# Will this change to a Trainium2 kernel pass its check?

The kernel runs 3 model parts in a row (tinystar, lstm, stablelm) on the 8 cores of one Trainium2 chip. It is written with Tile and Bass and kept as a source tree under src/, which a build step joins into one file. The check builds it, runs it in the instruction-level simulator with the race detector on, and compares the outputs with a reference. The source before the change passes.

## The change

~~~diff
--- a/src/duet.py
+++ b/src/duet.py
@@ -61,17 +61,14 @@
                 self.exchange.gather(sl.x[:], ls.first[:])
             if n == 3:
                 norm.power(lanes, c, sl)
-            if n == 5:
-                lanes.nc.gpsimd.memset(sl.qx[:], 0.0)
         with Section(lanes, "last_rows") as s:
             self.keys.turn(s, 32 - self.keys.next)
             self.stream.pump(s, 1)
             self.project(3)(s)
-        for px in sl.px:
-            lanes.nc.gpsimd.memset(px[:], 0.0)
         send_outputs()
         with Section(lanes, "decode") as s:
             d = attend.Decode(s, arena, c, sl)
+            d.prepare()
             for g in range(4):
                 d.scores(g)
             for g in range(4):
--- a/src/schedule.py
+++ b/src/schedule.py
@@ -38,11 +38,13 @@
     buffers = [*(t[:] for t in (*ts.kvall, *ls.xt, *ls.state, sl.x, sl.mixall, sl.y2all)), y0all[:, :, :], y1all[:, :, :]]
     vectors = lanes.dma("sl_vectors")
     with Exchange(tc, SENDS, buffers) as exchange:
-        tinystar.run(lanes, arena, c, ts, stream, exchange, ins)
-        with Section(lanes, "sl_small") as s:
-            stablelm_load.small(s, ins, sl, vectors)
-        with Section(lanes, "sl_columns") as s:
-            stablelm_load.columns(s, arena, c, sl, 4)
+        def between():
+            with Section(lanes, "sl_small") as s:
+                stablelm_load.small(s, ins, sl, vectors)
+        def before_last():
+            with Section(lanes, "sl_columns") as s:
+                stablelm_load.columns(s, arena, c, sl, 4)
+        tinystar.run(lanes, arena, c, ts, stream, exchange, ins, between, before_last)
         def send_outputs():
             exchange.gather(y0all[:, :, :], ls.y0[:])
             exchange.gather(y1all[:, :, :], ls.y1[:].rearrange("b s u -> b (s u)"))
--- a/src/stablelm/attend.py
+++ b/src/stablelm/attend.py
@@ -5,6 +5,11 @@
     def __init__(self, s, arena, c, p):
         self.s, self.nc, self.arena, self.c, self.p = s, s.lanes.nc, arena, c, p
         self.scored, self.turned, self.weighed, self.spreads, self.mixed, self.taken = ({} for _ in range(6))
+    def prepare(self):
+        s, p = self.s, self.p
+        for px in p.px:
+            s.dve.mark(self.nc.vector.memset(px[:], 0.0))
+        s.done(s.dve, *p.px)
     def scores(self, g):
         s, nc, p = self.s, self.nc, self.p
         ps = self.arena.bank(g)
--- a/src/stablelm/heads.py
+++ b/src/stablelm/heads.py
@@ -73,6 +73,7 @@
     return k
 def spread(s, arena, c, p, ready):
     nc = s.lanes.nc
+    n = s.dve.mark(nc.vector.memset(p.qx[:], 0.0))
     s.pe.wait(s.act, ready)
     for u, (lane, do) in enumerate(((s.dve, nc.vector.tensor_copy), (s.act, nc.scalar.copy))):
         ps = arena.bank16(6 + u)
@@ -81,6 +82,7 @@
             last = nc.tensor.transpose(ps[:, i * P:(i + 1) * P], p.qd[:, 2 * u + i, :], c.ident[:])
         k = s.pe.mark(last)
         lane.wait(s.pe, k)
+        lane.wait(s.dve, n)
         src = ps[:, 0:2 * P].rearrange("p (h b) -> p h b", b=BATCH)
         out = p.qx[:].rearrange("p b (h s) -> p s h b", s=2)
         for t in range(2):
--- a/src/stablelm/load.py
+++ b/src/stablelm/load.py
@@ -3,13 +3,12 @@
 from src.common.types import P, Alu
 from src.stablelm.config import BATCH, CHUNK, E, GROUPS, KT, OWN, PER
 def small(s, ins, p, lane):
-    act = s.lanes.nc.scalar
     for n, name in enumerate(("stablelm_g_a", "stablelm_b_a")):
-        s.load(lane, p.rows[n * KT:(n + 1) * KT, :], ins[name].rearrange("(r p) -> r p", p=P), engine=act)
+        s.load(lane, p.rows[n * KT:(n + 1) * KT, :], ins[name].rearrange("(r p) -> r p", p=P))
     for n, name in enumerate(("stablelm_b_q", "stablelm_b_k", "stablelm_b_v")):
-        s.load(lane, p.bias[:, n * OWN:(n + 1) * OWN], ins[name].rearrange("(o n) -> o n", o=1), engine=act)
+        s.load(lane, p.bias[:, n * OWN:(n + 1) * OWN], ins[name].rearrange("(o n) -> o n", o=1))
     for n, name in enumerate(("stablelm_cos", "stablelm_cos", "stablelm_sin", "stablelm_sin")):
-        s.load(lane, p.cs16[:, n, :], ins[name][0:1, :].partition_broadcast(P).rearrange("p o n -> p (o n)"), engine=act)
+        s.load(lane, p.cs16[:, n, :], ins[name][0:1, :].partition_broadcast(P).rearrange("p o n -> p (o n)"))
     s.done(lane, p.rows, p.bias, p.cs16)
 def columns(s, arena, c, p, bank):
     nc, n = s.lanes.nc, 2 * KT
--- a/src/tinystar/attend.py
+++ b/src/tinystar/attend.py
@@ -68,7 +68,8 @@
         s.pe.wait(s.act, self.keyed)
         s.pe.wait(s.dve, self.based[g])
         nc.tensor.matmul(ps, lhsT=p.kt[:, j, :], rhs=p.qt[:, g, first:], start=True, stop=False)
-        self.turned[g, j] = s.pe.mark(nc.tensor.matmul(ps[:, 0:P], lhsT=self.c.ident[:], rhs=p.maskt[:, j % 2, :], start=False, stop=True))
+        mask = p.maskt[:, j % 2].rearrange("p m n -> p (m n)")[:, 0:512 - first]
+        self.turned[g, j] = s.pe.mark(nc.tensor.matmul(ps, lhsT=self.c.ident[:], rhs=mask, start=False, stop=True))
         self.chunks.append(None)
     def weigh(self, g, j):
         s, p, n = self.s, self.p, 8 * g + j
--- a/src/tinystar/layers.py
+++ b/src/tinystar/layers.py
@@ -1,6 +1,6 @@
 from src.tinystar import attend, ffn, project, start
 from src.tinystar.config import E, LAYERS
-def run(lanes, arena, c, p, stream, exchange, ins):
+def run(lanes, arena, c, p, stream, exchange, ins, between, before_last):
     gap, vectors = start.run(lanes, arena, c, p, stream, ins)
     for l in range(LAYERS):
         project.run(lanes, arena, c, p, l)
@@ -11,5 +11,8 @@
         if l == 0:
             start.second_vectors(lanes, arena, c, p)
             lanes.nc.gpsimd.memset(p.qt[E:E + 1, :, :], 0.0)
+            between()
+        else:
+            before_last()
         ffn.run(lanes, arena, c, p, l, stream, ((1, 6), (1, 10))[l])
 
--- a/src/tinystar/load.py
+++ b/src/tinystar/load.py
@@ -9,8 +9,7 @@
     view = lambda name: ins[name][l, :, :].rearrange("(p k) n -> p k n", k=KT)
     return Load(p.wkv[l], (p.wkv[l][:, :, 0:E], view("tinystar_w_k")), (p.wkv[l][:, :, E:P], view("tinystar_w_v")))
 def vectors(s, ins, p, l, lane):
-    act = s.lanes.nc.scalar
-    load = lambda out, in_: s.load(lane, out, in_, engine=act)
+    load = lambda out, in_: s.load(lane, out, in_, engine=None if l else s.lanes.nc.scalar)
     for at, name in ((G_A, "g_a"), (B_A, "b_a"), (G_M, "g_m"), (B_M, "b_m")):
         load(p.vec16[l][:, at:at + KT], ins["tinystar_" + name][l, :].rearrange("(p k) -> p k", k=KT))
     load(p.vec16[l][:, B_UP:B_Q].rearrange("p (b k) -> p b k", k=KT), ins["tinystar_b_up"][l, :].rearrange("(b p k) -> p b k", p=P, k=KT))
--- a/src/tinystar/plan.py
+++ b/src/tinystar/plan.py
@@ -30,7 +30,7 @@
         self.hid = act.take("ts_hid", [P, FFN // P, P], BF16)
         const = arena.region("const", skip=2048)
         self.mask = const.take("ts_mask", [P, 2 * P], BF16)
-        self.maskt = const.take("ts_maskt", [P, 2, P], BF16)
+        self.maskt = const.take("ts_maskt", [P, 2, 4, P], BF16)
         self.rows = [const.take(f"ts_rows{l}", [1, 2 * D], BF16) for l in range(LAYERS)]
         self.vrows = [const.take(f"ts_vrows{l}", [VECTORS - B_Q, P], BF16) for l in range(LAYERS)]
         self.vec16 = [const.take(f"ts_vec16{l}", [P, B_Q], BF16) for l in range(LAYERS)]
--- a/src/tinystar/start.py
+++ b/src/tinystar/start.py
@@ -3,10 +3,11 @@
 from src.common.types import F32, P, Alu
 from src.tinystar import load
 from src.tinystar.config import E, EPS, HALF, LAYERS, NEG, ROWS
-def constants(nc, p, gap):
+def gaps(nc, gap):
     for g in range(P // ROWS):
         nc.gpsimd.iota(gap[ROWS * g:ROWS * (g + 1), :], [[-128, 2], [-1, 8], [-8, 16]], base=0, channel_multiplier=8,
                        allow_small_or_imprecise_dtypes=True)
+def rows_beyond(nc, p):
     nc.gpsimd.memset(p.qt[E:P, :, :], 0.0)
     nc.gpsimd.memset(p.kt[E:P, :, :], 0.0)
     nc.gpsimd.memset(p.kt[E:E + 1, :, :], 1.0)
@@ -22,13 +23,15 @@
         last = nc.tensor.transpose(ps[:, j * P:(j + 1) * P], p.mask[:, j * P:(j + 1) * P], c.ident[:])
     n = s.pe.mark(last)
     s.act.wait(s.pe, n)
-    s.act.mark(nc.scalar.copy(p.maskt[:].rearrange("p j n -> p (j n)"), ps))
-    s.done(s.dve, gap, p.mask, c.core)
+    s.act.mark(nc.scalar.copy(p.maskt[:, :, 0, :], ps.rearrange("p (j n) -> p j n", n=P)))
+    s.dve.mark(nc.vector.memset(p.maskt[:, :, 1:4, :], 0.0))
+    s.done(s.dve, gap, p.mask, p.maskt, c.core)
     s.done(s.act, p.maskt, arena.pairs[3])
     s.done(s.pe, arena.pairs[3])
 def run(lanes, arena, c, p, stream, ins):
     nc = lanes.nc
     gap = arena.region("act", skip=36 * 1024).take("gap", [P, 2 * P], F32)
+    gaps(nc, gap)
     tokens, vectors = lanes.dma("tokens"), [lanes.dma(f"vectors{l}") for l in range(LAYERS)]
     with Section(lanes, "start") as s:
         load.first(s, ins, c, p, tokens)
@@ -45,7 +48,7 @@
         s.done(s.dve, arena.pairs[2])
     return gap, vectors
 def later(lanes, arena, c, p, ins, gap, vectors):
-    constants(lanes.nc, p, gap)
+    rows_beyond(lanes.nc, p)
     with Section(lanes, "masks") as s:
         masks(s, arena, c, p, gap)
         load.vectors(s, ins, p, 1, vectors[1])
~~~

## Review

The change moves sections inside tinystar.run and widens ts_maskt. What does src/schedule.py order before and after the moved sections?

~~~text
$ cat -n src/schedule.py | sed -n '1,54p'
1	from src.common.arena import Arena
2	from src.common.consts import Consts
3	from src.common.exchange import Exchange
4	from src.common.order import Lanes, Section
5	from src.common.stream import Stream
6	from src.common.types import BF16, P
7	from src.duet import Duet
8	from src.lstm import load as lstm_load
9	from src.lstm.config import SEQS, STEPS
10	from src.lstm.plan import Plan as LstmPlan
11	from src.stablelm import load as stablelm_load
12	from src.stablelm.keys import Keys
13	from src.stablelm.plan import Plan as StablelmPlan
14	from src.tinystar import layers as tinystar
15	from src.tinystar import load as tinystar_load
16	from src.tinystar.config import D
17	from src.tinystar.plan import Plan as TinystarPlan
18	SENDS = 2 + STEPS + STEPS + 1 + 2 + 2 + 1
19	def all_loads(ins, c, ts, ls, sl):
20	    first, second = tinystar_load.loads(ins, ts, 0), tinystar_load.loads(ins, ts, 1)
21	    keys = stablelm_load.cache(sl.keys, ins["stablelm_k_past"])
22	    values = stablelm_load.cache(sl.values, ins["stablelm_v_past"])
23	    w_q, w_k, w_v, w_o = stablelm_load.weights(ins, sl)
24	    slots = ts.slots.tensors
25	    w_back, w_in, h0a, h0b, c0, *rest = lstm_load.loads(ins, c, ls)
26	    start = [w_v.over(slots[6]), w_in.over(slots[0]), w_back.over(slots[1]), h0a.over(slots[0]), h0b.over(slots[1]), c0.over(slots[6]), *rest]
27	    return [*first, *second[:3], *keys[:2], *second[3:9], w_q, w_k, *second[9:], *start, *keys[2:], *values, w_o]
28	def run(tc, ins, outs):
29	    nc = tc.nc
30	    arena, lanes = Arena(nc), Lanes(tc)
31	    ts, ls, sl = TinystarPlan(arena), LstmPlan(arena), StablelmPlan(arena)
32	    y0all = nc.dram_tensor("y0all", [P, 8, D], BF16)
33	    y1all = nc.dram_tensor("y1all", [SEQS, 8, STEPS * P], BF16)
34	    c = Consts(lanes, arena)
35	    stream = Stream(lanes)
36	    stream.add(all_loads(ins, c, ts, ls, sl))
37	    keys = Keys(lanes, arena, c, sl)
38	    buffers = [*(t[:] for t in (*ts.kvall, *ls.xt, *ls.state, sl.x, sl.mixall, sl.y2all)), y0all[:, :, :], y1all[:, :, :]]
39	    vectors = lanes.dma("sl_vectors")
40	    with Exchange(tc, SENDS, buffers) as exchange:
41	        tinystar.run(lanes, arena, c, ts, stream, exchange, ins)
42	        with Section(lanes, "sl_small") as s:
43	            stablelm_load.small(s, ins, sl, vectors)
44	        with Section(lanes, "sl_columns") as s:
45	            stablelm_load.columns(s, arena, c, sl, 4)
46	        def send_outputs():
47	            exchange.gather(y0all[:, :, :], ls.y0[:])
48	            exchange.gather(y1all[:, :, :], ls.y1[:].rearrange("b s u -> b (s u)"))
49	            nc.sync.dma_start(out=outs[0].rearrange("(i c) d -> i c d", c=8), in_=y0all[:, :, :])
50	            for n in range(STEPS):
51	                rows = outs[1][n * SEQS:(n + 1) * SEQS, :].rearrange("b (r u) -> b r u", u=P)
52	                nc.sync.dma_start(out=rows, in_=y1all[:, :, n * P:(n + 1) * P])
53	        Duet(lanes, arena, c, ls, sl, keys, stream, exchange).run(ts.x, send_outputs)
54	    nc.sync.dma_start(out=outs[2][:, :], in_=sl.y2all[:].rearrange("b r n -> b (r n)"))
~~~

Who else may share bytes with the widened ts_maskt turns on placement. What offsets does src/tinystar/plan.py give ts_maskt and its followers in const?

~~~text
$ cat -n src/tinystar/plan.py | sed -n '1,39p'
1	from src.common.stream import Slots
2	from src.common.types import BF16, F32, P
3	from src.tinystar.config import B_Q, D, E, FFN, GROUPS, JT, KT, LAYERS, VECTORS
4	class Plan:
5	    def __init__(self, arena):
6	        act = arena.region("act")
7	        self.x = [act.take(f"ts_x{h}", [P, D // 2], F32) for h in range(2)]
8	        self.kvall = [act.take("ts_kvall0", [P, 8, P], BF16)]
9	        self.wkv = [act.take("ts_wkv0", [P, KT, P], BF16)]
10	        act = arena.region("act", skip=12 * 1024)
11	        self.kvall.append(act.take("ts_kvall1", [P, 8, P], BF16))
12	        self.wkv.append(act.take("ts_wkv1", [P, KT, P], BF16))
13	        self.xn = act.take("ts_xn", [P, D], BF16)
14	        self.ht = act.take("ts_ht", [P, KT, P], BF16)
15	        self.qt = act.take("ts_qt", [P, GROUPS, 512], BF16)
16	        self.kt = act.take("ts_kt", [P, JT, P], BF16)
17	        self.kv = act.take("ts_kv", [P, P], BF16)
18	        self.vrow = act.take("ts_vrow", [P, JT, P], BF16)
19	        self.vt = act.take("ts_vt", [P, JT, E], BF16)
20	        self.st = act.take("ts_st", [P, 2, 6], F32)
21	        self.mv = act.take("ts_mv", [P, 2], F32)
22	        self.rstd = act.take("ts_rstd", [P, 1], F32)
23	        self.top = act.take("ts_top", [P, 12], BF16)
24	        self.pt = [act.take(f"ts_pt{i}", [P, 512], BF16) for i in range(4)]
25	        self.ones = act.take("ts_ones", [P, E], BF16)
26	        self.inv = act.take("ts_inv", [P, 4], F32)
27	        self.diag = act.take("ts_diag", [P, 4, P], BF16)
28	        self.wide = act.take("ts_wide", [E, 512], F32)
29	        self.mix = act.take("ts_mix", [P, KT, P], BF16)
30	        self.hid = act.take("ts_hid", [P, FFN // P, P], BF16)
31	        const = arena.region("const", skip=2048)
32	        self.mask = const.take("ts_mask", [P, 2 * P], BF16)
33	        self.maskt = const.take("ts_maskt", [P, 2, P], BF16)
34	        self.rows = [const.take(f"ts_rows{l}", [1, 2 * D], BF16) for l in range(LAYERS)]
35	        self.vrows = [const.take(f"ts_vrows{l}", [VECTORS - B_Q, P], BF16) for l in range(LAYERS)]
36	        self.vec16 = [const.take(f"ts_vec16{l}", [P, B_Q], BF16) for l in range(LAYERS)]
37	        self.vec = [const.take(f"ts_vec{l}", [P, VECTORS], F32) for l in range(LAYERS)]
38	        ring = arena.region("ring")
39	        self.slots = Slots([ring.take(f"ts_w{i}", [P, 6, D], BF16) for i in range(7)])
~~~

The tinystar part of the const region starts after a skip of 2048 bytes; other plans may overlap. What bytes do the tiles of src/lstm/plan.py take?

~~~text
$ cat -n src/lstm/plan.py | sed -n '1,30p'
1	from src.common.types import BF16, F32, P
2	from src.lstm.config import FT, HID, KT, PER, SEQS, STEPS
3	class Plan:
4	    def __init__(self, arena):
5	        early = arena.region("act", skip=3072)
6	        self.xt = [early.take(f"ls_xt{n}", [P, 8, FT * PER], BF16) for n in range(STEPS)]
7	        act = arena.region("act", skip=12 * 1024)
8	        self.state = [act.take(f"ls_state{i}", [P, 2, KT, SEQS], BF16) for i in range(4)]
9	        self.h0t = act.take("ls_h0t", [P, KT, SEQS], BF16)
10	        self.xs = [act.take(f"ls_xs{i}", [P, 2, FT, SEQS], BF16) for i in range(4)]
11	        self.xown = act.take("ls_xown", [P, STEPS, SEQS], BF16)
12	        self.send = [act.take(f"ls_send{i}", [P, SEQS], BF16) for i in range(2)]
13	        self.cell = [act.take(f"ls_cell{i}", [P, SEQS], F32) for i in range(2)]
14	        self.gate = act.take("ls_gate", [P, 4, SEQS], F32)
15	        self.prod = act.take("ls_prod", [P, 2, SEQS], F32)
16	        self.xsend = act.take("ls_xsend", [P, STEPS, FT, PER], BF16)
17	        self.yt = act.take("ls_yt", [P, 2, SEQS], BF16)
18	        self.y1 = act.take("ls_y1", [SEQS, STEPS, P], BF16)
19	        self.y0 = arena.region("act", skip=46080).take("y0", [P, FT * P], BF16)
20	        const = arena.region("const", skip=11 * 1024)
21	        self.w_own = const.take("ls_w_own", [P, KT, P], BF16)
22	        self.b_in = const.take("ls_b_in", [1, 4 * P], BF16)
23	        self.b_own = const.take("ls_b_own", [P, 1], F32)
24	        self.w_in = arena.region("ring").take("ls_w_in", [P, KT, 4 * P], BF16)
25	        self.w_back = arena.region("ring", skip=9 * 1024).take("ls_w_back", [P, KT, 4 * P], BF16)
26	        self.h0 = [arena.region("ring", skip=(8 + 9 * i) * 1024).take(f"ls_h0{i}", [SEQS, HID // 2], BF16) for i in range(2)]
27	        late = arena.region("ring", skip=62 * 1024)
28	        self.c0 = late.take("ls_c0", [SEQS, P], BF16)
29	        self.b_row = late.take("ls_b_row", [1, P], BF16)
30	        self.first = late.take("ls_first", [P, P], BF16)
~~~

The new prepare call clears the px tiles in the decode section. Who reads and writes px and which waits order them in src/stablelm/attend.py?

~~~text
$ cat -n src/stablelm/attend.py | sed -n '1,80p'
1	from src.common.types import P, Act, Alu, Axis
2	from src.stablelm.config import CHUNK, E, GROUPS, HEADS, OWN, PER, SCALE
3	from src.stablelm.heads import regroup
4	class Decode:
5	    def __init__(self, s, arena, c, p):
6	        self.s, self.nc, self.arena, self.c, self.p = s, s.lanes.nc, arena, c, p
7	        self.scored, self.turned, self.weighed, self.spreads, self.mixed, self.taken = ({} for _ in range(6))
8	    def scores(self, g):
9	        s, nc, p = self.s, self.nc, self.p
10	        ps = self.arena.bank(g)
11	        for b in range(g * PER, (g + 1) * PER):
12	            keys = p.keys[b // CHUNK]
13	            for pair in range(2):
14	                at = (2 * (b % PER) + pair) * 8
15	                last = nc.tensor.matmul(ps[:, at:at + 8], lhsT=keys[:, b % CHUNK, pair * P:(pair + 1) * P], rhs=p.qx[:, b, :],
16	                                        start=at == 0, stop=at == 504, skip_group_check=True)
17	        self.scored[g] = s.pe.mark(last)
18	        s.done(s.pe, p.qx, self.arena.pairs[g // 2], *p.keys[2 * g:2 * g + 2])
19	    def rows(self, g):
20	        s, nc, p = self.s, self.nc, self.p
21	        s.dve.wait(s.pe, self.scored[g])
22	        src = self.arena.bank(g).rearrange("p (b r h s) -> p h r s b", r=2, h=HEADS, s=2)
23	        out = p.turned[:, g, :].rearrange("p (r s k) -> p r s k", r=2, s=2)
24	        for h in range(HEADS):
25	            rows = slice(h * PER, (h + 1) * PER)
26	            s.dve.mark(nc.vector.transpose(out[rows], src[rows, h]))
27	        s.done(s.dve, self.arena.pairs[g // 2])
28	    def top(self, g):
29	        s, nc, p = self.s, self.nc, self.p
30	        base = p.stat[:, 1, g:g + 1]
31	        s.dve.wait_self()
32	        s.dve.mark(nc.vector.reduce_max(base, p.turned[:, g, :], axis=Axis.X))
33	        s.dve.wait_self()
34	        self.turned[g] = s.dve.mark(nc.vector.tensor_scalar(base, base, p.stat[:, 0, g:g + 1], -SCALE, Alu.max, Alu.mult))
35	    def weigh(self, g):
36	        s, nc, p = self.s, self.nc, self.p
37	        col = lambda i: p.stat[:, i, g:g + 1]
38	        s.act.wait(s.dve, self.turned[g])
39	        s.act.mark(nc.scalar.activation(p.weights[:, g, :], p.turned[:, g, :], Act.Exp, bias=col(1), scale=SCALE, accum_out=col(3)))
40	        self.weighed[g] = s.act.mark(nc.scalar.activation(col(2), col(0), Act.Exp, bias=col(1), scale=SCALE))
41	    def spread(self, g):
42	        s, nc, p = self.s, self.nc, self.p
43	        col = lambda i: p.stat[:, i, g:g + 1]
44	        s.dve.wait(s.act, self.weighed[g])
45	        s.dve.mark(nc.vector.tensor_tensor(col(4), col(3), col(2), Alu.add))
46	        s.dve.wait_self()
47	        s.dve.mark(nc.vector.reciprocal(col(4), col(4)))
48	        s.dve.wait_self()
49	        s.dve.mark(nc.vector.tensor_scalar(p.weights[:, g, :], p.weights[:, g, :], col(4), None, Alu.mult))
50	        s.dve.mark(nc.vector.tensor_tensor(col(5), col(2), col(4), Alu.mult))
51	        s.dve.wait_self()
52	        src = p.weights[:, g, :].rearrange("p (r s k) -> p r s k", r=2, s=2)
53	        out = p.px[g][:].rearrange("p b r (h s) -> p h r s b", s=2)
54	        for h in range(HEADS):
55	            rows = slice(h * PER, (h + 1) * PER)
56	            self.spreads[g] = s.dve.mark(nc.vector.transpose(out[rows, h], src[rows]))
57	        s.done(s.act, p.turned, p.stat, p.weights)
58	        s.done(s.dve, p.turned, p.stat, p.weights, p.px[g])
59	    def mix(self, g):
60	        s, nc, p = self.s, self.nc, self.p
61	        s.claim(s.pe, 4 + g)
62	        s.pe.wait(s.dve, self.spreads[g])
63	        ps = self.arena.bank(4 + g)[:, 0:8 * PER]
64	        for b in range(g * PER, (g + 1) * PER):
65	            values, at = p.values[b // CHUNK], b % PER * 8
66	            s.arrived(s.pe, values)
67	            for pair in range(2):
68	                last = nc.tensor.matmul(ps[:, at:at + 8], lhsT=values[:, b % CHUNK, pair * P:(pair + 1) * P], rhs=p.px[g][:, b % PER, pair, :],
69	                                        start=at == 0 and pair == 0, stop=b % PER == PER - 1 and pair == 1, skip_group_check=True)
70	        n = s.pe.mark(last)
71	        src = ps.rearrange("p (b h s) -> p s h b", h=HEADS, s=2)
72	        counts = []
73	        for t, (lane, do) in enumerate(((s.act, nc.scalar.copy), (s.dve, nc.vector.tensor_copy))):
74	            lane.wait(s.pe, n)
75	            rows = slice(t * E, (t + 1) * E)
76	            counts.append((lane, lane.mark(do(p.m1[rows, :, g * PER:(g + 1) * PER], src[rows, t]))))
77	            s.done(lane, p.m1, self.arena.pairs[2 + g // 2])
78	        self.taken[g] = counts
79	        s.done(s.pe, p.px[g], self.arena.pairs[2 + g // 2], *p.values[2 * g:2 * g + 2])
80	    def new_weights(self, half):
~~~

The lines read show ts_maskt widening from 512 to 2048 bytes, which moves ts_rows to ts_vec up by 1536 while ls_w_own starts at 11264 (lstm/plan.py line 20). What are the constants that fix these ends?

~~~text
$ grep -rnE = src/tinystar/config.py
1:LAYERS = 2
2:TOKENS, D, HEADS, E, FFN = 1024, 768, 12, 64, 3072
3:KT = D // 128
4:EPS = 1e-5
5:SCALE = 0.125
6:NEG = -1e30
7:JT = 8
8:HALF = D // 2
9:GROUPS, PER = 3, 4
10:ROWS = 32
11:G_A, B_A, G_M, B_M, B_UP, B_Q, B_KV = 0, 6, 12, 18, 24, 48, 60
12:VECTORS = 61
~~~

With B_Q 48, VECTORS 61 and D 768, ts_vec160 moves to 11264 to 11360, ts_vec161 to 11456, ts_vec0 to 11712 and ts_vec1 to 11968, into ls_w_own; old end was 10432. Other hazards may lie in the clearing of qx and px. When does the load order in src/lstm/load.py place w_own?

~~~text
$ cat -n src/lstm/load.py | sed -n '1,18p'
1	import concourse.bass as bass
2	from src.common.stream import Load
3	from src.common.types import P
4	from src.lstm.config import GATES, HID
5	def gate_columns(pid, w, src):
6	    view = src.rearrange("(k p) (g c u) -> p g c k u", p=P, g=4, c=8)
7	    return Load(w, *((w[:, :, q * P:(q + 1) * P], view[:, g, bass.ds(pid, 1), :, :].rearrange("p c k u -> p (c k) u")) for q, g in enumerate(GATES)))
8	def own(pid, view):
9	    return view[:, bass.ds(pid, 1)]
10	def loads(ins, c, p):
11	    bias = ins["lstm_b_in"].rearrange("(o g c u) -> o g c u", o=1, g=4, c=8)
12	    b_in = Load(p.b_in, *((p.b_in[:, q * P:(q + 1) * P], bias[:, g, bass.ds(c.pid, 1), :].rearrange("o c u -> o (c u)")) for q, g in enumerate(GATES)))
13	    c0 = own(c.pid, ins["lstm_c0"].rearrange("b (c u) -> b c u", c=8)).rearrange("b c u -> b (c u)")
14	    b_row = own(c.pid, ins["lstm_b_o"].rearrange("(o c n) -> o c n", o=1, c=8)).rearrange("o c n -> o (c n)")
15	    w_own = own(c.pid, ins["lstm_w_o"].rearrange("(k p) (c u) -> p c k u", p=P, c=8)).rearrange("p c k u -> p (c k) u")
16	    h0 = [Load(t, (t[:], ins["lstm_h0"][:, i * HID // 2:(i + 1) * HID // 2])) for i, t in enumerate(p.h0)]
17	    return [gate_columns(c.pid, p.w_back, ins["lstm_w_back"]), gate_columns(c.pid, p.w_in, ins["lstm_w_in"]), *h0, Load(p.c0, (p.c0[:], c0)),
18	            Load(p.b_row, (p.b_row[:], b_row)), b_in, Load(p.w_own, (p.w_own[:], w_own))]
~~~

w_own is the last LSTM load (lstm/load.py line 18), queued after the second Tinystar layer in schedule.py line 27, with no over(...) partner in line 26. How does src/common/stream.py issue loads, and what orders a load against earlier users of the same bytes?

~~~text
$ cat -n src/common/stream.py | sed -n '1,42p'
1	RING = 10
2	class Load:
3	    def __init__(self, tensor, *copies):
4	        self.tensor, self.copies, self.names = tensor, copies, [tensor.name]
5	    def over(self, *tensors):
6	        self.names += [t.name for t in tensors]
7	        return self
8	class Slots:
9	    def __init__(self, tensors):
10	        self.tensors, self.put, self.got = tensors, 0, 0
11	    def free(self, s, *tensors):
12	        s.done(s.pe, *tensors)
13	        for t in tensors:
14	            s.give(t.name, s.pe)
15	    def load(self, view):
16	        self.put += 1
17	        t = self.tensors[(self.put - 1) % len(self.tensors)]
18	        return Load(t, (t[:], view))
19	    def halves(self, low, high):
20	        load = self.load(low)
21	        half = load.tensor.shape[0] // 2
22	        return Load(load.tensor, (load.tensor[0:half], low), (load.tensor[half:], high))
23	    def take(self):
24	        self.got += 1
25	        return self.tensors[(self.got - 1) % len(self.tensors)]
26	class Stream:
27	    def __init__(self, lanes):
28	        self.lanes = lanes
29	        self.rings = [lanes.dma(f"ring{i}") for i in range(RING)]
30	        self.loads, self.sent = [], 0
31	    def add(self, loads):
32	        self.loads += loads
33	    def pump(self, s, n=1):
34	        for load in self.loads[self.sent:self.sent + n]:
35	            lane = self.rings[self.sent % RING]
36	            s.sp.wait(lane, lane.n)
37	            s.claim(s.sp, *load.names)
38	            for out, in_ in load.copies:
39	                s.load(lane, out, in_)
40	            s.done(lane, load.tensor)
41	            s.arrivals[load.tensor.name] = (lane, lane.n)
42	            self.sent += 1
~~~

stream.py line 37 claims only credits of the load's own names. Whether it shares a section with readers of ts_vec1 turns on position. How many loads precede it, as listed in src/tinystar/load.py?

~~~text
$ cat -n src/tinystar/load.py | sed -n '1,46p'
1	import concourse.bass as bass
2	from src.common.stream import Load
3	from src.common.types import P, Alu
4	from src.tinystar.config import B_A, B_KV, B_M, B_Q, B_UP, D, E, G_A, G_M, HEADS, KT, SCALE
5	def first(s, ins, c, p, lane):
6	    view = ins["tinystar_x"].rearrange("(i c) d -> i c d", c=8)[:, bass.ds(c.pid, 1), :]
7	    return s.load(lane, p.xn[:], view.rearrange("i c d -> i (c d)"), p.xn)
8	def key_value_weights(ins, p, l):
9	    view = lambda name: ins[name][l, :, :].rearrange("(p k) n -> p k n", k=KT)
10	    return Load(p.wkv[l], (p.wkv[l][:, :, 0:E], view("tinystar_w_k")), (p.wkv[l][:, :, E:P], view("tinystar_w_v")))
11	def vectors(s, ins, p, l, lane):
12	    act = s.lanes.nc.scalar
13	    load = lambda out, in_: s.load(lane, out, in_, engine=act)
14	    for at, name in ((G_A, "g_a"), (B_A, "b_a"), (G_M, "g_m"), (B_M, "b_m")):
15	        load(p.vec16[l][:, at:at + KT], ins["tinystar_" + name][l, :].rearrange("(p k) -> p k", k=KT))
16	    load(p.vec16[l][:, B_UP:B_Q].rearrange("p (b k) -> p b k", k=KT), ins["tinystar_b_up"][l, :].rearrange("(b p k) -> p b k", p=P, k=KT))
17	    heads = ins["tinystar_b_q"][l, :].rearrange("(h e) -> h e", e=E)
18	    for h, name in enumerate(("b_k", "b_v")):
19	        cols = slice(h * E, (h + 1) * E)
20	        load(p.vrows[l][0:HEADS, cols], heads)
21	        load(p.vrows[l][HEADS:HEADS + 1, cols], ins["tinystar_" + name][l:l + 1, :])
22	    for h, name in enumerate(("b_o", "b_down")):
23	        load(p.rows[l][0:1, h * D:(h + 1) * D], ins["tinystar_" + name][l:l + 1, :])
24	    s.done(lane, p.vrows[l], p.rows[l], p.vec16[l])
25	def vector_columns(s, arena, c, p, l, bank, lane):
26	    nc = s.lanes.nc
27	    n = HEADS + 1
28	    ps = arena.bank16(bank)[:, 0:n]
29	    s.pe.wait(lane, lane.n)
30	    k = s.pe.mark(nc.tensor.transpose(ps, p.vrows[l][:], c.ident[0:n, 0:n]))
31	    s.done(s.pe, p.vrows[l])
32	    s.dve.wait(lane, lane.n)
33	    s.dve.mark(nc.vector.tensor_copy(p.vec[l][:, 0:B_Q], p.vec16[l][:]))
34	    s.dve.wait(s.pe, k)
35	    s.dve.mark(nc.vector.tensor_scalar(p.vec[l][:, B_Q:B_KV], ps[:, 0:HEADS], SCALE, None, Alu.mult))
36	    s.dve.mark(nc.vector.tensor_copy(p.vec[l][:, B_KV:B_KV + 1], ps[:, HEADS:n]))
37	    s.done(s.dve, p.vec[l], p.vec16[l])
38	def blocks(ins, p, l):
39	    view = lambda name: ins[name][l, :, :].rearrange("(p k) n -> p k n", k=KT)
40	    up = view("tinystar_w_up")
41	    down = ins["tinystar_w_down"][l, :, :].rearrange("(b p k) n -> b p k n", p=P, k=KT)
42	    w_o = ins["tinystar_w_o"][l, :, :].rearrange("(u k e) n -> u e k n", u=2, e=E)
43	    loads = [p.slots.load(view("tinystar_w_q")), p.slots.halves(w_o[0], w_o[1])]
44	    return loads + [p.slots.load(up[:, :, b * D:(b + 1) * D]) for b in range(4)] + [p.slots.load(down[b]) for b in range(4)]
45	def loads(ins, p, l):
46	    return [key_value_weights(ins, p, l), *blocks(ins, p, l)]
~~~

schedule.py line 27 and load.py lines 43 to 46 give 11 loads per layer, so w_own stands at 11 + 3 + 2 + 6 + 2 + 2 + 9 = 35. Where are the pumps that may reach load 35?

~~~text
$ grep -rnE 'pump\(|pump|free\(|vec\[|\.rows\[|vrows' src
src/duet.py:12:    def pump(self, n):
src/duet.py:13:        return lambda s: self.stream.pump(s, n)
src/duet.py:42:            (self.second_drive, self.own_inputs(0), self.turn(2), self.by_step(2), self.by_step(3), self.pump(1)),
src/duet.py:43:            (self.own_inputs(1), self.drive(1, range(4)), self.turn(2), self.pump(2)),
src/duet.py:44:            (self.project(0), self.first_rows, self.turn(2), self.by_step(4), self.pump(1)),
src/duet.py:45:            (self.by_step(5), self.own_inputs(2), self.drive(2, range(4)), self.statistics, self.turn(2), self.pump(1)),
src/duet.py:46:            (self.turned, self.by_step(6), self.turn(2), self.pump(1)),
src/duet.py:47:            (self.by_step(7), self.own_inputs(3), self.drive(3, range(4)), self.qkv(0), self.pump(1)),
src/duet.py:48:            (self.qkv(1), self.project(1), self.turn(1), self.pump(2)),
src/duet.py:49:            (self.spread, self.project(2), self.turn(2), self.pump(2)),
src/duet.py:56:            self.stream.pump(s, 3)
src/duet.py:68:            self.stream.pump(s, 1)
src/tinystar/start.py:35:        stream.pump(s, 2)
src/tinystar/project.py:6:    vec = p.vec[l]
src/tinystar/project.py:16:            out = norm.scale(s, lane, p.ht[:, k, :], ps[:, i * P:(i + 1) * P], vec[:, gain + k:gain + k + 1], vec[:, bias + k:bias + k + 1])
src/tinystar/project.py:28:    s.dve.mark(s.lanes.nc.vector.tensor_scalar(p.kv[:], out, p.vec[l][:, B_KV:B_KV + 1], None, Alu.add))
src/tinystar/project.py:39:            src, bias = out[rows].rearrange("p (m i) -> p m i", i=ROWS), p.vec[l][rows, B_Q + h:B_Q + h + 1]
src/tinystar/project.py:46:    p.slots.free(s, w)
src/tinystar/project.py:48:    s.done(s.dve, p.qt, p.vec[l])
src/tinystar/project.py:49:    s.done(s.act, p.qt, p.vec[l])
src/tinystar/plan.py:35:        self.vrows = [const.take(f"ts_vrows{l}", [VECTORS - B_Q, P], BF16) for l in range(LAYERS)]
src/tinystar/ffn.py:15:        bias = p.rows[l][:, row + cols.start:row + cols.stop]
src/tinystar/ffn.py:35:                p.slots.free(s, weights[t // 6])
src/tinystar/ffn.py:40:                                                bias=p.vec[l][:, B_UP + t:B_UP + t + 1]))
src/tinystar/ffn.py:48:        p.slots.free(s, w_o)
src/tinystar/ffn.py:49:        stream.pump(s, loads[0])
src/tinystar/ffn.py:51:        s.done(s.pe, p.mix, p.rows[l], c.ones, pairs[1])
src/tinystar/ffn.py:60:        s.done(s.act, p.ht, p.hid, p.vec[l], pairs[0], pairs[2], pairs[3])
src/tinystar/ffn.py:61:        stream.pump(s, loads[1])
src/tinystar/ffn.py:64:        p.slots.free(s, *downs)
src/tinystar/ffn.py:65:        s.done(s.pe, p.hid, p.rows[l], pairs[1], c.ident, c.ones)
src/tinystar/ffn.py:67:        s.done(s.dve, p.ht, p.vec[l], pairs[1], pairs[3], *p.x)
src/tinystar/attend.py:139:        stream.pump(s, loads)
src/tinystar/load.py:20:        load(p.vrows[l][0:HEADS, cols], heads)
src/tinystar/load.py:21:        load(p.vrows[l][HEADS:HEADS + 1, cols], ins["tinystar_" + name][l:l + 1, :])
src/tinystar/load.py:23:        load(p.rows[l][0:1, h * D:(h + 1) * D], ins["tinystar_" + name][l:l + 1, :])
src/tinystar/load.py:24:    s.done(lane, p.vrows[l], p.rows[l], p.vec16[l])
src/tinystar/load.py:30:    k = s.pe.mark(nc.tensor.transpose(ps, p.vrows[l][:], c.ident[0:n, 0:n]))
src/tinystar/load.py:31:    s.done(s.pe, p.vrows[l])
src/tinystar/load.py:33:    s.dve.mark(nc.vector.tensor_copy(p.vec[l][:, 0:B_Q], p.vec16[l][:]))
(49 lines in all)
~~~

The grep put pumps in tinystar/start.py line 35, attend.py line 139 and ffn.py lines 49 and 61, with a vec reader in ffn.py line 40. In src/tinystar/ffn.py, does the last pump of layer 1 share a section with reads of ts_vec1?

~~~text
$ cat -n src/tinystar/ffn.py | sed -n '1,67p'
1	from src.common import norm
2	from src.common.order import Section
3	from src.common.types import P, Act, Alu
4	from src.tinystar.config import B_M, B_UP, D, EPS, FFN, G_M, HALF, KT
5	from src.tinystar.project import normed
6	UP_BANKS = (4, 5, 0, 1, 4, 5)
7	def residual(s, arena, c, p, l, lhs, weights, row, ready):
8	    nc, n = s.lanes.nc, 6 * len(weights)
9	    for h in range(2):
10	        cols, out = slice(h * HALF, (h + 1) * HALF), arena.bank(2 + h)[:, 0:HALF]
11	        for k in range(n):
12	            ready(k)
13	            s.arrived(s.pe, weights[k // 6])
14	            nc.tensor.matmul(out, lhsT=lhs[:, k, :], rhs=weights[k // 6][:, k % 6, cols], start=k == 0, stop=False)
15	        bias = p.rows[l][:, row + cols.start:row + cols.stop]
16	        m = s.pe.mark(nc.tensor.matmul(out, lhsT=c.ones[:, 0:P], rhs=bias, start=False, stop=True))
17	        s.dve.wait(s.pe, m)
18	        s.dve.mark(nc.vector.tensor_tensor(p.x[h][:], p.x[h][:], out, Alu.add))
19	        s.dve.wait_self()
20	        s.dve.mark(nc.vector.bn_stats(p.st[:, h, :], p.x[h][:]))
21	def up(s, arena, p, l, weights, tiles):
22	    nc, groups = s.lanes.nc, []
23	    for g, bank in enumerate(UP_BANKS):
24	        if g >= 4:
25	            s.pe.wait(s.act, groups[g - 4])
26	        for i in range(4):
27	            t = 4 * g + i
28	            w = weights[t // 6][:, :, t % 6::6]
29	            for k in range(KT):
30	                s.pe.wait(*tiles[k])
31	                last = nc.tensor.matmul(arena.bank(bank)[:, i * P:(i + 1) * P], lhsT=w[:, k, :], rhs=p.ht[:, k, :], start=k == 0, stop=k == KT - 1)
32	            if i == 3 or t % 6 == 5:
33	                n = s.pe.mark(last)
34	            if t % 6 == 5:
35	                p.slots.free(s, weights[t // 6])
36	        s.act.wait(s.pe, n)
37	        for i in range(4):
38	            t = 4 * g + i
39	            n = s.act.mark(nc.scalar.activation(p.hid[:, t, :], arena.bank(bank)[:, i * P:(i + 1) * P], Act.Gelu_apprx_tanh,
40	                                                bias=p.vec[l][:, B_UP + t:B_UP + t + 1]))
41	        groups.append(n)
42	    return groups
43	def run(lanes, arena, c, p, l, stream, loads):
44	    pairs = arena.pairs
45	    with Section(lanes, f"out{l}") as s:
46	        w_o = p.slots.take()
47	        residual(s, arena, c, p, l, p.mix, [w_o], 0, lambda k: None)
48	        p.slots.free(s, w_o)
49	        stream.pump(s, loads[0])
50	        norm.finish_stats(s, p, EPS)
51	        s.done(s.pe, p.mix, p.rows[l], c.ones, pairs[1])
52	        s.done(s.dve, pairs[1], *p.x)
53	    norm.power(lanes, c, p)
54	    with Section(lanes, f"ffn{l}") as s:
55	        tiles = normed(s, arena, c, p, l, G_M, B_M)
56	        s.done(s.dve, p.mv, p.xn)
57	        ups = [p.slots.take() for _ in range(4)]
58	        groups = up(s, arena, p, l, ups, tiles)
59	        s.done(s.pe, p.ht, p.xn, pairs[0], pairs[2], pairs[3])
60	        s.done(s.act, p.ht, p.hid, p.vec[l], pairs[0], pairs[2], pairs[3])
61	        stream.pump(s, loads[1])
62	        downs = [p.slots.take() for _ in range(4)]
63	        residual(s, arena, c, p, l, p.hid, downs, D, lambda k: s.pe.wait(s.act, groups[k // 4]))
64	        p.slots.free(s, *downs)
65	        s.done(s.pe, p.hid, p.rows[l], pairs[1], c.ident, c.ones)
66	        norm.finish_stats(s, p, EPS)
67	        s.done(s.dve, p.ht, p.vec[l], pairs[1], pairs[3], *p.x)
~~~

ffn1 reads ts_vec1 at line 40 on the scalar engine and issues 10 loads at line 61 in one section, so position 35 decides. attend.py line 139 takes its count from a caller. What counts does src/tinystar/layers.py pass for each layer?

~~~text
$ cat -n src/tinystar/layers.py | sed -n '1,14p'
1	from src.tinystar import attend, ffn, project, start
2	from src.tinystar.config import E, LAYERS
3	def run(lanes, arena, c, p, stream, exchange, ins):
4	    gap, vectors = start.run(lanes, arena, c, p, stream, ins)
5	    for l in range(LAYERS):
6	        project.run(lanes, arena, c, p, l)
7	        exchange.gather(p.kvall[l][:], p.kv[:])
8	        if l == 0:
9	            start.later(lanes, arena, c, p, ins, gap, vectors)
10	        attend.run(lanes, arena, c, p, l, stream, (7, 8)[l])
11	        if l == 0:
12	            start.second_vectors(lanes, arena, c, p)
13	            lanes.nc.gpsimd.memset(p.qt[E:E + 1, :, :], 0.0)
14	        ffn.run(lanes, arena, c, p, l, stream, ((1, 6), (1, 10))[l])
~~~

layers.py gives 7 and 8, so pumps total 2 + 7 + 1 + 6 + 8 + 1 + 10 = 35, and the tenth load at ffn.py line 61 in ffn1 is w_own. How far does ls_w_own reach, and which KT and HID does src/lstm/config.py hold?

~~~text
$ grep -rnE = src/lstm/config.py
1:STEPS, SEQS, HID = 8, 96, 1024
2:KT = HID // 128
3:FT = 6
4:FIRST_I, PER = 32, 12
5:GATES = (0, 1, 3, 2)
6:IN, FORGET, OUT, CELL = range(4)
7:PITCH = 256
8:EARLY = 4
~~~

HID 1024 gives KT 8, so ls_w_own spans 11264 to 13312 and covers ts_vec1 at 11712 to 11956. The lines read let w_own be written in ffn1 while the scalar engine may still read ts_vec1. Does the check on the changed kernel report that conflict, or something earlier?

## Verdict

1. plan.py line 33 widens ts_maskt from 512 to 2048 bytes. It starts at 2048 + 512 = 2560, so ts_rows run 4608 to 10752, ts_vrows to 11264, ts_vec16 to 11456, ts_vec0 to 11712 and ts_vec1 to 11956. ls_w_own spans 11264 to 13312, hence ts_vec1 lies inside it. Before, ts_vec1 lay below 10432.
2. Pumps give 2 + 7 + 1 + 6 + 8 + 1 + 10 = 35 loads; w_own is load 35, the tenth at ffn.py line 61, inside ffn1.
3. In ffn1, stream.py line 37 makes the sync queue wait for slot credits of the tensor lane. The last, slot 1, follows up's final matmul.
4. After that matmul the scalar engine still runs the final GELUs, which read ts_vec1 bias columns (ffn.py lines 36 to 40). Nothing orders w_own's write behind them: this weighs most and likely ends as a data race.
5. px: attend.py line 51 waits for the vector memsets before the transposes. qx: the added waits cover both writers. The mask tail adds zeros, and masks lists ts_maskt for both engines.
6. Open: qx against other readers of its act bytes in the same section, and the detector's address matching.

Forecast: data race.

## The check

~~~text
tile_stack_tinystar_lstm_stablelm.py: 32 modules, 1447 lines
E   concourse.bass_interp.WorkerRaceCondition: Worker process crashed during simulation: 1 (exit code 1), 2 (exit code 1), 3 (exit code 1), 4 (exit code 1), 5 (exit code 1), 6 (exit code 1), 7 (exit code 1), 8 (exit code 1)
E   Worker 1 raised bass_rust.RaceCondition: Single-core race (core 0)
E   WRITE(timed_kernel/ls_w_own_166) without proper synchronization with prior op READ(timed_kernel/ts_vec1_130) which is Activation instruction #133, but this WRITE is only synchronized with Activation instructions through #132. The current op is SDMA packets on HWDGE queue of SP (qSPDynamicHW) engines 0,1,2,3,4,5,6,7,8,9,10,11,12,13,14,15 (#69 on engine 0).
E   Prior Instruction I-1849 : ACT Activation wait:S[lane_pe]>=178 out=[dt.bfloat16@timed_kernel/ts_hid_120_set+1024:[[3072, 128], [1, 128]]] in=[dt.float32@banks01_set:[[1024, 128], [1, 128]], dt.float32@timed_kernel/ts_vec1_130_set+32:[[61, 128], [1, 1]], 1, 0] func=ActivationFunctionType.Gelu_apprx_tanh  update:S[lane_act]++1 layer=timed_kernel
E   Current Instruction I-1964 :  SP DMACopy wait:S[Pool_88]>=12 out=[dt.bfloat16@timed_kernel/ls_w_own_166_set:[[1024, 128], [128, 8], [1, 128]], R64[SP_bcreg0_lo:SP_bcreg0_hi]] in=[dt.bfloat16@lstm_w_o_set:R[SP_tmp_5239][[1024, 128], [131072, 8], [1, 128]], R64[SP_bcreg0_lo:SP_bcreg0_hi]] queue=qSPDynamicHW mode=Copy oob_is_err=True cce_op=AluOpType.bypass single_packet=False ant_dge_precooked=True  update:S[ring4]+=16 layer=timed_kernel
E   Prior READ AP: PhysicalAccessPattern(ap=[[61, 128], [1, 1]], offset=32, dtype=dt.float32, dynamic_ap_info=None, memref='timed_kernel/ts_vec1_130', memsetref='timed_kernel/ts_vec1_130_set', shape_register=None, bass_ap=None)
E   Current WRITE AP: PhysicalAccessPattern(ap=[[1024, 128], [128, 8], [1, 128]], offset=0, dtype=dt.bfloat16, dynamic_ap_info=None, memref='timed_kernel/ls_w_own_166', memsetref='timed_kernel/ls_w_own_166_set', shape_register=None, bass_ap=None)
E   Shadow view of prior READ:891
E   Shadow view of current WRITE:1017
E   Prior Instruction Traceback:
E     File "test_sim_stack_tinystar_lstm_stablelm.py", line 1161, in test_tile_stack_tinystar_lstm_stablelm
E       _rtest()
E     File "test_sim_stack_tinystar_lstm_stablelm.py", line 867, in test_tile_stack_tinystar_lstm_stablelm
E       _ret = tile_stack_tinystar_lstm_stablelm_kernel(tc, ins, outs)
E     File "src/main.py:9, in tile_stack_tinystar_lstm_stablelm_kernel
E       schedule__run(tc, ins, outs)
E     File "src/schedule.py:47, in schedule__run
E       tinystar_layers__run(lanes, arena, c, ts, stream, exchange, ins, between, before_last)
E     File "src/tinystar/layers.py:17, in tinystar_layers__run
E       tinystar_ffn__run(lanes, arena, c, p, l, stream, ((1, 6), (1, 10))[l])
E     File "src/tinystar/ffn.py:58, in tinystar_ffn__run
E       groups = tinystar_ffn__up(s, arena, p, l, ups, tiles)
E     File "src/tinystar/ffn.py:39, in tinystar_ffn__up
E       n = s.act.mark(nc.scalar.activation(p.hid[:, t, :], arena.bank(bank)[:, i * common_types__P:(i + 1) * common_types__P], common_types__Act.Gelu_apprx_tanh,
E   Current Instruction Traceback:
E     File "test_sim_stack_tinystar_lstm_stablelm.py", line 1161, in test_tile_stack_tinystar_lstm_stablelm
E       _rtest()
E     File "test_sim_stack_tinystar_lstm_stablelm.py", line 867, in test_tile_stack_tinystar_lstm_stablelm
E       _ret = tile_stack_tinystar_lstm_stablelm_kernel(tc, ins, outs)
E     File "src/main.py:9, in tile_stack_tinystar_lstm_stablelm_kernel
E       schedule__run(tc, ins, outs)
E     File "src/schedule.py:47, in schedule__run
E       tinystar_layers__run(lanes, arena, c, ts, stream, exchange, ins, between, before_last)
E     File "src/tinystar/layers.py:17, in tinystar_layers__run
E       tinystar_ffn__run(lanes, arena, c, p, l, stream, ((1, 6), (1, 10))[l])
E     File "src/tinystar/ffn.py:61, in tinystar_ffn__run
E       stream.pump(s, loads[1])
E     File "src/common/stream.py:39, in pump
E       s.load(lane, out, in_)
E     File "src/common/order.py:52, in load
E       n = lane.mark((engine or self.lanes.nc.sync).dma_start(out=out, in_=in_), 16)
E   caused by RuntimeError: in instruction I-1964: OpDebugInfo(OpDebugInfoData { op_name: None, tensorizer_id: None, filename: Some("tile_stack_tinystar_lstm_stablelm.py"), lineno: Some(101), bass_funcname: Some("common_order__Section.load"), kernel_name: Some("test_tile_stack_tinystar_lstm_stablelm:timed_kernel"), 
E   (The other workers' errors are in this exception's `raised`, and on stderr.)
1 failed
~~~

## Finding the cause

The output shows w_own writing over ts_vec1 in ffn1 without order against the scalar read, as the addresses had indicated. The widened tile needs 2048 bytes elsewhere. Which placements over the whole of src use the act region past the end of ts_hid?

~~~text
$ grep -rnE 'region\(|\.place\(|REGIONS' src
src/tinystar/start.py:33:    gap = arena.region("act", skip=36 * 1024).take("gap", [P, 2 * P], F32)
src/tinystar/plan.py:6:        act = arena.region("act")
src/tinystar/plan.py:10:        act = arena.region("act", skip=12 * 1024)
src/tinystar/plan.py:31:        const = arena.region("const", skip=2048)
src/tinystar/plan.py:38:        ring = arena.region("ring")
src/common/arena.py:4:REGIONS = {
src/common/arena.py:22:        return self.arena.place(name, shape, dtype, at)
src/common/arena.py:31:    def region(self, name, skip=0):
src/common/arena.py:32:        start, size = REGIONS[name]
src/common/consts.py:7:        region = arena.region("const")
src/common/consts.py:12:        scratch = arena.region("ring")
src/lstm/plan.py:5:        early = arena.region("act", skip=3072)
src/lstm/plan.py:7:        act = arena.region("act", skip=12 * 1024)
src/lstm/plan.py:19:        self.y0 = arena.region("act", skip=46080).take("y0", [P, FT * P], BF16)
src/lstm/plan.py:20:        const = arena.region("const", skip=11 * 1024)
src/lstm/plan.py:24:        self.w_in = arena.region("ring").take("ls_w_in", [P, KT, 4 * P], BF16)
src/lstm/plan.py:25:        self.w_back = arena.region("ring", skip=9 * 1024).take("ls_w_back", [P, KT, 4 * P], BF16)
src/lstm/plan.py:26:        self.h0 = [arena.region("ring", skip=(8 + 9 * i) * 1024).take(f"ls_h0{i}", [SEQS, HID // 2], BF16) for i in range(2)]
src/lstm/plan.py:27:        late = arena.region("ring", skip=62 * 1024)
src/stablelm/plan.py:7:        const = arena.region("const", skip=14 * KB + 512)
src/stablelm/plan.py:16:        raw = arena.region("raw")
src/stablelm/plan.py:18:        self.w.append(arena.region("ring", skip=54 * KB).take("sl_wv", [P, KT, OWN], BF16))
src/stablelm/plan.py:19:        self.w_o = arena.region("ring", skip=9 * KB).take("sl_w_o", [P, KT, OWN], BF16)
src/stablelm/plan.py:20:        keys = arena.region("keys")
src/stablelm/plan.py:22:        self.values = [arena.region(name, skip=skip).take(f"sl_v{i}", [P, CHUNK, RUN], BF16) for i, (name, skip) in enumerate(VALUES)]
src/stablelm/plan.py:23:        early = arena.region("act")
src/stablelm/plan.py:30:        early = arena.region("act", skip=3 * KB)
src/stablelm/plan.py:35:        self.xn = arena.region("act", skip=43904).take("sl_xn", [P, HALF], BF16)
src/stablelm/plan.py:36:        late = arena.region("act", skip=12 * KB)
src/stablelm/plan.py:41:        self.ht = arena.region("act", skip=26112).take("sl_ht", [P, KT, P], BF16)
src/stablelm/plan.py:42:        late = arena.region("act", skip=26112)
~~~

The complete list shows act tiles after ts_hid (ends 42560) as sl_xn at 43904 and y0 at 46080, beside what ls and sl tiles reach. The clearing of qx inside its section stays open. Which sizes in src/stablelm/config.py fix where sl_qx lies over the ls_xt tiles?

~~~text
$ cat -n src/stablelm/config.py | sed -n '1,10p'
1	BATCH, D, HEADS, E, PAST = 128, 2048, 4, 64, 128
2	HALF = D // 2
3	KT = D // 128
4	OWN = HEADS * E
5	RUN = 4 * E
6	GROUPS, PER = 4, 32
7	CHUNK = 16
8	ROT = 8
9	EPS = 1e-6
10	SCALE = 0.125
~~~

sl_qx lies in the act region from 3072 upward. Which tiles does src/lstm/steps.py touch in the section that runs spread?

~~~text
$ cat -n src/lstm/steps.py | sed -n '1,26p'
1	from src.common.order import Section
2	from src.lstm import cell
3	from src.lstm.config import EARLY, STEPS
4	from src.lstm.start import send_inputs
5	def run(lanes, arena, c, p, n, exchange, pieces):
6	    i, t = divmod(n, 2)
7	    with Section(lanes, f"step{n}") as s:
8	        if n == 0:
9	            state = p.h0t
10	            first, ready = cell.back(s, arena, p, 0, 0, state)
11	            for k in range(2):
12	                cell.by_step(s, s.dve, p, 0, k)
13	            s.pe.wait(s.dve, 1)
14	            cell.drive(s, arena, c, p, 0, range(4), (0,))
15	            first = ready = s.pe.n
16	        else:
17	            state = p.state[(n - 1) // 2]
18	            first, ready = cell.back(s, arena, p, i, t, state[:, (n - 1) % 2])
19	        s.done(s.pe, state)
20	        cell.advance(s, arena, p, i, t, ready)
21	        s.sp.wait(s.pe, first)
22	        for piece in pieces:
23	            piece(s)
24	    exchange.gather(p.state[i][:, t], p.send[t][:])
25	    if EARLY + n < STEPS:
26	        send_inputs(p, exchange, EARLY + n)
~~~

The projection runs beside spread in the eighth group of pieces. Which tiles do the functions in src/lstm/project.py read and write there?

~~~text
$ cat -n src/lstm/project.py | sed -n '1,35p'
1	import concourse.bass as bass
2	from src.common.types import P, Alu
3	from src.lstm.config import FT, KT, SEQS
4	def own_columns(s, c, p, i, lane):
5	    src = p.xs[i][:, :, bass.ds(c.pid % FT, 1), :].rearrange("p t f b -> p t (f b)")
6	    s.load(lane, p.xown[:, 2 * i:2 * i + 2, :], src, p.xown, p.xs[i])
7	def pair(s, arena, c, p, i, bank):
8	    nc = s.lanes.nc
9	    ps = arena.bank(bank)[:, 0:2 * SEQS]
10	    s.claim(s.pe, bank)
11	    for k in range(KT):
12	        last = nc.tensor.matmul(ps, lhsT=p.w_own[:, k, :], rhs=p.state[i][:, :, k, :], start=k == 0, stop=k == KT - 1)
13	    n = s.pe.mark(last)
14	    s.dve.wait(s.pe, n)
15	    n = s.dve.mark(nc.vector.scalar_tensor_tensor(p.yt[:].rearrange("p t b -> p (t b)"), ps, p.b_own[:, 0:1],
16	                                                  p.xown[:, 2 * i:2 * i + 2, :].rearrange("p t b -> p (t b)"), Alu.add, Alu.add))
17	    s.pe.wait(s.dve, n)
18	    ps = arena.bank16(bank)[0:SEQS, 0:2 * P]
19	    for t in range(2):
20	        last = nc.tensor.transpose(ps[:, t * P:(t + 1) * P], p.yt[:, t, :], c.ident[:])
21	    n = s.pe.mark(last)
22	    s.act.wait(s.pe, n)
23	    s.give(bank, s.act, s.act.mark(nc.scalar.copy(p.y1[:, 2 * i:2 * i + 2, :].rearrange("p t u -> p (t u)"), ps)))
24	    s.done(s.pe, p.w_own, p.state[i], p.yt, c.ident, arena.pairs[bank // 2])
25	    s.done(s.dve, p.yt, p.b_own, p.xown, arena.pairs[bank // 2])
26	    s.done(s.act, p.y1, arena.pairs[bank // 2])
27	def first_rows(s, arena, c, p, bank):
28	    nc = s.lanes.nc
29	    ps = arena.bank16(bank)[:, 0:P]
30	    s.claim(s.pe, bank)
31	    n = s.pe.mark(nc.tensor.transpose(ps, p.yt[:].rearrange("p t b -> p (t b)")[:, 0:P], c.ident[:]))
32	    s.dve.wait(s.pe, n)
33	    s.give(bank, s.dve, s.dve.mark(nc.vector.tensor_copy(p.first[:], ps)))
34	    s.done(s.pe, p.yt)
35	    s.done(s.dve, p.first)
~~~

The projection lines show its tiles; the step section also calls cell.py. Which tiles does src/lstm/cell.py read and write, and does any of them lie on the bytes of sl_qx?

~~~text
$ cat -n src/lstm/cell.py | sed -n '1,54p'
1	from src.common.types import P, Act, Alu
2	from src.lstm.config import CELL, FORGET, FT, IN, KT, OUT, PER, PITCH, SEQS
3	def gates_of(arena, i):
4	    return arena.bank(2 * (i % 2), 2)
5	def by_step(s, lane, p, i, t):
6	    src = p.xt[2 * i + t]
7	    view = src[:].rearrange("p r (f b) -> p f b r", f=FT)
8	    do = {s.dve: s.lanes.nc.vector.tensor_copy, s.act: s.lanes.nc.scalar.copy, s.pool: s.lanes.nc.gpsimd.tensor_copy}[lane]
9	    n = lane.mark(do(p.xs[i][:, t].rearrange("p f (b r) -> p f b r", r=8), view))
10	    s.done(lane, p.xs[i], src)
11	    return n
12	def drive(s, arena, c, p, i, quarters, steps=(0, 1)):
13	    nc, gates = s.lanes.nc, gates_of(arena, i)
14	    s.claim(s.pe, ("inputs", i), ("gates", i % 2))
15	    for q in quarters:
16	        out = gates[:, q * PITCH + steps[0] * SEQS:q * PITCH + (steps[-1] + 1) * SEQS]
17	        for k in range(KT):
18	            nc.tensor.matmul(out, lhsT=p.w_in[:, k, q * P:(q + 1) * P], rhs=p.xs[i][:, steps[0]:steps[-1] + 1, k % FT, :], start=i > 0 and q % 2 == 0 and k == 0, stop=False,
19	                             skip_group_check=True)
20	        last = nc.tensor.matmul(out, lhsT=p.b_in[:, q * P:(q + 1) * P], rhs=c.ones[:, 0:len(steps) * SEQS], start=False, stop=False,
21	                                skip_group_check=True)
22	    s.done(s.pe, p.w_in, p.b_in, p.xs[i], c.ones, arena.pairs[i % 2], at=s.pe.mark(last))
23	def back(s, arena, p, i, t, state):
24	    nc, gates = s.lanes.nc, gates_of(arena, i)
25	    for q in (IN, FORGET, OUT, CELL):
26	        at = q * PITCH + t * SEQS
27	        for k in range(KT):
28	            last = nc.tensor.matmul(gates[:, at:at + SEQS], lhsT=p.w_back[:, k, q * P:(q + 1) * P], rhs=state[:, k, :], start=i + t == 0 and q % 2 == 0 and k == 0,
29	                                    stop=k == KT - 1, skip_group_check=True)
30	            if q == IN and k == 0:
31	                first = s.pe.mark(last)
32	    s.done(s.pe, p.w_back, arena.pairs[i % 2], at=s.pe.mark(last))
33	    return first, s.pe.n
34	def advance(s, arena, p, i, t, ready):
35	    nc, gates = s.lanes.nc, gates_of(arena, i)
36	    view = gates.rearrange("p (q n) -> p q n", n=PITCH)[:, :, t * SEQS:(t + 1) * SEQS]
37	    old, new = p.cell[t], p.cell[1 - t]
38	    s.act.wait(s.pe, ready)
39	    sig = s.act.mark(nc.scalar.activation(p.gate[:, 0:3, :], view[:, 0:3, :], Act.Sigmoid))
40	    tan = s.act.mark(nc.scalar.activation(p.gate[:, CELL, :], view[:, CELL, :], Act.Tanh))
41	    s.give(("gates", i % 2), s.act, tan)
42	    s.dve.wait(s.act, sig)
43	    s.dve.mark(nc.vector.tensor_tensor(p.prod[:, 1, :], p.gate[:, FORGET, :], old[:], Alu.mult))
44	    s.dve.wait(s.act, tan)
45	    s.dve.mark(nc.vector.tensor_tensor(p.prod[:, 0, :], p.gate[:, IN, :], p.gate[:, CELL, :], Alu.mult))
46	    s.dve.wait_self()
47	    n = s.dve.mark(nc.vector.tensor_tensor(new[:], p.prod[:, 0, :], p.prod[:, 1, :], Alu.add))
48	    s.act.wait(s.dve, n)
49	    n = s.act.mark(nc.scalar.activation(p.prod[:, 0, :], new[:], Act.Tanh))
50	    s.dve.wait(s.act, n)
51	    s.done(s.act, p.prod, new)
52	    s.dve.mark(nc.vector.tensor_tensor(p.send[t][:], p.gate[:, OUT, :], p.prod[:, 0, :], Alu.mult))
53	    s.done(s.dve, p.gate, p.prod, p.send[t], *p.cell)
54	    s.done(s.act, p.gate, arena.pairs[i % 2])
~~~

In cell.py, by_step reads the ls_xt tiles, of which ls_xt4 to ls_xt6 share bytes with sl_qx: it spans 8192 to 10240 (from 3072 + 3072 + 1024 + 1024), and these aliases are read in earlier steps, by_step(4) to by_step(6) in duet.py lines 44 to 46. Does moving ts_maskt behind ts_hid in act, 42560 to 44608, cure the conflict?

The message names the w_own DMA on the sync queue (ffn.py line 61, stream.py line 39) writing ls_w_own unordered against the GELU reading ts_vec1 (ffn.py line 39). The change to plan.py line 33 widens ts_maskt from 512 to 2048 bytes, which pushes ts_vec1 to 11712, inside ls_w_own at 11264 to 13312; ts_vec1 ended below 10432 before. Both accesses lie in section ffn1, where Tile adds no order between them. The waits that stream.py line 37 gives the sync queue there are for freed weight slots, marked by the tensor engine. The tensor engine had waited for the second GELU group (ffn.py line 25), so the GELUs from t = 8 on, offset 32 of ts_vec1, stay unordered. The widened tile fits behind ts_hid, where act holds 42560 to 44608.

~~~diff
--- a/src/tinystar/plan.py
+++ b/src/tinystar/plan.py
@@ -30,7 +30,7 @@
         self.hid = act.take("ts_hid", [P, FFN // P, P], BF16)
         const = arena.region("const", skip=2048)
         self.mask = const.take("ts_mask", [P, 2 * P], BF16)
-        self.maskt = const.take("ts_maskt", [P, 2, 4, P], BF16)
+        self.maskt = act.take("ts_maskt", [P, 2, 4, P], BF16)
         self.rows = [const.take(f"ts_rows{l}", [1, 2 * D], BF16) for l in range(LAYERS)]
         self.vrows = [const.take(f"ts_vrows{l}", [VECTORS - B_Q, P], BF16) for l in range(LAYERS)]
         self.vec16 = [const.take(f"ts_vec16{l}", [P, B_Q], BF16) for l in range(LAYERS)]
~~~

The check likely passes. The const tiles of Tinystar then end at 9920, below ls_w_own at 11264. ts_maskt at 42560 to 44608 overlaps sl_xn at 43904, which is used after attend1 in later sections, so Tile orders the two at section edges.

~~~text
tile_stack_tinystar_lstm_stablelm.py: 32 modules, 1447 lines
Relative error of output 0 in the simulator: 4.693e-03
Relative error of output 1 in the simulator: 4.932e-03
Relative error of output 2 in the simulator: 6.082e-03
1 passed
~~~

## Why

In src/tinystar/plan.py the change widens ts_maskt in const from 512 to 2048 bytes, which pushes ts_vec1 to 11712, inside ls_w_own (11264 to 13312). In section ffn1, the tenth load of the pump at ffn.py line 61 writes ls_w_own on the sync queue, while GELUs on the scalar engine read ts_vec1. The race detector's RaceCondition names the GELU at offset 32 of ts_vec1, t = 8, as unordered against that write. Moving ts_maskt behind ts_hid in act, with nothing else edited, passed; this also took ts_vec160, ts_vec161 and ts_vec0 off ls_w_own, so the runs do not separate those overlaps. In these runs, the ls_w_own load and the ts_vec1 reads in ffn1, with no wait ordering the load behind the later reads, held on separate bytes and failed on shared ones.

Read before the verdict: src/schedule.py:1-54, src/tinystar/plan.py:1-39, src/lstm/plan.py:1-30, src/stablelm/attend.py:1-80, src/lstm/load.py:1-18, src/common/stream.py:1-42, src/tinystar/load.py:1-46, src/tinystar/ffn.py:1-67, src/tinystar/layers.py:1-14.
